# Will this change to a Trainium2 kernel pass its check?

The kernel runs 3 model parts in a row (w2v, aftf, olmo1) on the 8 cores of one Trainium2 chip. It is written with Tile and Bass and kept as a source tree under src/, which a build step joins into one file. The check builds it, runs it in the instruction-level simulator with the race detector on, and compares the outputs with a reference. The source before the change passes.

## The change

~~~diff
--- a/src/aftf/enter.py
+++ b/src/aftf/enter.py
@@ -8,7 +8,7 @@
     with section(K, "enter_aftf") as s:
         ready = norms.mean_var(s, nc, sc)
         s.dve.wait(norms.rstd(s, nc, sc, EPS, a["power"][0:64, 0:1], ready))
-        s.dve.tick(norms.normalize(nc, a["zg2"][:, :], x[:, :], sc))
+        s.pool.wait(s.dve.tick(norms.normalize(nc, a["zg2"][:, :], x[:, :], sc)))
         s.pool.tick(nc.gpsimd.tensor_tensor(out=a["xC"][:, :], in0=x[:, :], in1=a["bo2"][:, :], op=ALU.add))
         s.last(s.dve, x, a["zg2"], a["stg2"])
         s.last(s.pool, x, a["xC"], a["bo2"], a["power"])
--- a/src/aftf/plan.py
+++ b/src/aftf/plan.py
@@ -3,9 +3,9 @@
 PLAN = {
     "pos": (42 * KB, (128, 4, 512), BF16, 6, 9),
     "nearT": (156 * KB + 256, (128, 1280), BF16, 0, 10),
-    "wq2": (22 * KB, (128, 8, 128), BF16, 8, 10),
-    "wk2": (24 * KB, (128, 8, 128), BF16, 8, 10),
-    "wv2": (20 * KB, (128, 8, 128), BF16, 8, 10),
+    "wq2": (22 * KB, (128, 8, 128), BF16, 6, 10),
+    "wk2": (24 * KB, (128, 8, 128), BF16, 6, 10),
+    "wv2": (20 * KB, (128, 8, 128), BF16, 6, 10),
     "wup2": (26 * KB, (128, 8, 512), BF16, 8, 14),
     "wdn2": (34 * KB, (128, 4, 1024), BF16, 8, 14),
     "wo2": (70 * KB, (128, 8, 1024), BF16, 8, 12),
@@ -30,7 +30,7 @@
     "bo2": (199 * KB, (64, 1024), BF16, 5, 8),
     "bd2": (201 * KB, (64, 1024), BF16, 5, 15),
     "vec2": (197 * KB + 160, (128, 40), F32, 0, 15),
-    "rows2": (32 * KB + 256, (1, 4992), BF16, 1, 7),
+    "rows2": (32 * KB + 256, (1, 4992), BF16, 0, 5),
     "stg2": (197 * KB + 512, (128, 3, 16), F32, 4, 15),
     "negmax": (198 * KB + 512, (128, 8), F32, 0, 10),
     "bkrow": (198 * KB + 128, (1, 128), BF16, 0, 10),
--- a/src/olmo1/plan.py
+++ b/src/olmo1/plan.py
@@ -1,7 +1,7 @@
 from src.common.types import BF16, F32
 KB = 1024
 AT = {"gate00": 0, "gate01": 8, "up00": 46, "up01": 54, "gate10": 16, "gate11": 86, "up10": 8, "up11": 54}
-SPAN = {"gate00": (3, 15), "up00": (3, 15), "gate01": (3, 12), "up01": (3, 11), "gate10": (13, 16), "up10": (13, 16), "gate11": (13, 16), "up11": (12, 16)}
+SPAN = {"gate00": (3, 15), "up00": (3, 15), "gate01": (3, 6), "up01": (3, 6), "gate10": (13, 16), "up10": (8, 16), "gate11": (13, 16), "up11": (8, 16)}
 DOWN = {"dn00": (70, 13), "dn01": (78, 13), "dn10": (165, 16), "dn11": (26, 16)}
 PLAN = {
     **{n: (o * KB, (128, 8, 512), BF16, *SPAN[n]) for n, o in AT.items()},
--- a/src/schedule.py
+++ b/src/schedule.py
@@ -29,55 +29,56 @@
     load.entered(K)
     consts.make(K)
     qkv.zeros(K)
-    load_(K, "late_rows", load.late_rows(K))
+    load_(K, "late_rows", load.late_rows(K) + aftf_load.rows(K))
     K.read_rank()
     with exchange.round_of(K, 6, "h0_1", "mixA_d", "mixB_d", "hA_d", "pA_d0", "pA_d1"):
         w2v_enter.rows_first(K)
         gather(K, "h0_1", "h0_s")
         both = attend.Attend(K, (w2v.A, w2v.B))
-        rest = qkv.Rest(K, load.project(K) + load.kept(K) + load.after(K) + load.up(K))
+        rest = qkv.Rest(K, load.project(K) + load.kept(K) + load.after(K) + load.up(K) + olmo1_load.vectors(K))
         attend.steps(K, both, 12, rest, head=lambda s: w2v_enter.tiles(K, s))
         scatter(K, "mixA_d", "mixA_s")
-        attend.steps(K, both, 5, rest, kept=attend.FLIPS)
-        project.matmuls(K, A, aftf_load.rows(K) + olmo1_load.gate_up(K, "up00"))
+        attend.steps(K, both, 5, rest, kept=attend.FLIPS, loads=olmo1_load.gate_up(K, "up00", "up01"))
+        project.matmuls(K, A, olmo1_load.gate_up(K, "gate00", "gate01"))
         project.statistics(K, A)
+        aftf_load.columns(K)
         project.norm(K, A)
         project.columns(K, A)
         gather(K, "hA_d", "hA_s")
         project.bias(K, A)
-        attend.steps(K, both, 7, rest)
+        attend.steps(K, both, 7)
         tables.load(K, ACTF.Gelu_apprx_tanh)
-        mlp.run(K, A, range(4), loads=load.down(K) + olmo1_load.vectors(K) + aftf_load.positions(K) + olmo1_load.gate_up(K, "up01"))
-        mlp.run(K, A, downs=range(4))
+        olmo1_load.cast(K)
+        fold = olmo1_fold.Fold(K, 0)
+        olmo1_fold.steps(K, fold)
+        mlp.run(K, A, range(4), loads=load.down(K) + aftf_load.positions(K) + aftf_load.early(K) + aftf_load.after(K))
+        mlp.run(K, A, downs=range(4), dve=False)
         scatter(K, "pA_d0", "pA_s0")
-        mlp.run(K, A, downs=range(4, 8))
+        mlp.run(K, A, downs=range(4, 8), dve=False)
         pA = scatter(K, "pA_d1", "pA_s1", later=True)
         attend.steps(K, both, 4)
-        aftf_load.columns(K)
         pA()
         scatter(K, "mixB_d", "mixB_s")
     with exchange.round_of(K, 5, "x1_d", "hB_d", "mix2_d", "h2_d0", "h2_d1"):
-        finish.run(K, A, ("stg2", 0), aftf_load.early(K) + aftf_load.after(K))
+        finish.run(K, A, ("stg2", 0), olmo1_load.gate_up(K, "up11", "up10"))
         enter.run(K, a["yA"])
         project.columns(K, aftf_groups.ENTER)
         x1 = gather(K, "x1_d", "x1_s", later=True)
         project.matmuls(K, B)
         near.weigh(K)
         project.statistics(K, B)
+        near.flip(K)
         project.norm(K, B)
         project.columns(K, B)
-        near.flip(K)
-        olmo1_load.cast(K)
         x1()
         gather(K, "hB_d", "hB_s")
         project.bias(K, B)
-        warm.run(K, 5)
-        mix.run(K, aftf_load.late(K) + olmo1_load.gate_up(K, "gate00"))
+        mix.run(K, aftf_load.late(K))
         scatter(K, "mix2_d", "mix2_s")
-        fold = olmo1_fold.Fold(K, 0)
+        fold = olmo1_fold.Fold(K, 1)
         olmo1_fold.steps(K, fold, 8)
         mlp.run(K, B, (0, 1))
-        project.matmuls(K, P, aftf_load.mlp(K) + olmo1_load.gate_up(K, "gate01"))
+        project.matmuls(K, P, aftf_load.mlp(K))
         project.statistics(K, P)
         project.norm(K, P)
         mlp.run(K, B, (2,))
@@ -85,11 +86,10 @@
             project.columns(K, p)
             gather(K, p.hd, p.h)
         project.bias(K, P)
-        olmo1_fold.steps(K, fold)
         mlp.run(K, B, (3,), (0, 1), dve=False)
     with exchange.round_of(K, 7, "p2_0_d0", "p2_0_d1", "z3_d", "pB_d0", "pB_d1", "y0_root", "y1_root0"):
         stores.send_stripes(K, a["y0_root"], w2v.A.stripes, a["yA"])
-        mlp.run(K, C, range(4), range(4), loads=olmo1_load.gate_up(K, "up11", "up10", "gate10"))
+        mlp.run(K, C, range(4), range(4), loads=olmo1_load.gate_up(K, "gate10"))
         scatter(K, "p2_0_d0", "p2_0_s0")
         mlp.run(K, C, downs=range(4, 8))
         scatter(K, "p2_0_d1", "p2_0_s1")
@@ -103,7 +103,7 @@
         mlp.run(K, D, range(4))
         down.residual(K)
         tables.load(K, ACTF.Silu)
-        olmo1_fold.steps(K, olmo1_fold.Fold(K, 1))
+        olmo1_fold.steps(K, fold)
         warm.run(K, 3)
         z3()
         scatter(K, "pB_d0", "pB_s0")
--- a/src/w2v/attend.py
+++ b/src/w2v/attend.py
@@ -114,12 +114,14 @@
         step = nc.vector.tensor_scalar(out=dst, in0=src, scalar1=a["vec1"][:, BV : BV + 1], scalar2=None, op0=ALU.add)
     s.last(s.dve, mixed, a["vec1"], a.pair[2])
     return s.dve.tick(step)
-def steps(K, attend, n, rest=None, kept=FLIPS[:1], head=None):
+def steps(K, attend, n, rest=None, kept=FLIPS[:1], head=None, loads=()):
     with section(K, f"attend{attend.i}") as s:
         if head:
             head(s)
         attend.into(s)
-        for _ in range(n):
+        for i in range(n):
             attend.step(rest)
+            if i == 0:
+                K.stream.put(K, s, loads, (s.pe, s.pe.n))
     assert len(attend.copied) == len(attend.flipped) or attend.flipped[-1][1] in kept, "the transposes of a paused unit would be lost"
 
--- a/src/w2v/plan.py
+++ b/src/w2v/plan.py
@@ -3,7 +3,7 @@
 PLAN = {
     **{f"xt{t}": ((46 + 2 * t) * KB, (128, 1024), BF16, 0, 0) for t in range(5)},
     "xe1": (56 * KB, (80, 1024), BF16, 0, 0),
-    "sq": (33 * KB, (128, 4, 1024), BF16, 0, 0),
+    "sq": (147 * KB + 512, (128, 4, 1024), BF16, 0, 0),
     "h0_s": (58 * KB, (128, 8, 80), BF16, 0, 1),
     "h0_0": (0, (128, 8, 640), BF16, 0, 2),
     "h0_1": (10 * KB, (128, 8, 640), BF16, 0, 2),
--- a/src/w2v/qkv.py
+++ b/src/w2v/qkv.py
@@ -38,8 +38,8 @@
 def parity(cols, odd):
     return cols.rearrange("p (i two) -> p i two", two=2)[:, :, odd]
 class Rest:
-    CHUNKS = {2: (1, 1), 3: (1, 1), 4: (1, 1), 5: (2, 1), 6: (1, 1), 7: (1, 0), 12: (3, 0), 13: (0, 1), 14: (0, 1), 15: (0, 1)}
-    WARM = {0: 3, 1: 7, 7: 1, 9: 2, 10: 3, 13: 2, 14: 2, 15: 2, 16: 3, **{i: 3 for i in range(17, 24)}}
+    CHUNKS = {2: (2, 1), 3: (2, 1), 4: (2, 1), 5: (2, 1), 12: (3, 0), 13: (0, 1), 14: (0, 1), 15: (0, 1)}
+    WARM = {0: 3, 1: 7, 6: 2, 7: 2, 9: 2, 10: 3, 13: 2, 14: 2, 15: 2, 16: 5}
     NEEDS = (5, 11, 12)
     def __init__(self, K, loads):
         self.K, self.h0, self.h1, self.marks, self.loads = K, K.A["h0_0"], K.A["h0_1"], [], loads
@@ -53,7 +53,7 @@
         if not place and i in self.NEEDS:
             s.pe.wait(*self.marks)
         if place == 2 and i in self.WARM:
-            bank = 7 if 7 < i < 12 or i > 16 else 5
+            bank = 7 if 5 < i < 12 else 5
             s.pe.wait(*self.free[bank])
             warm.matmuls(K, K.A.bank(bank), self.WARM[i])
             s.last(s.pe, K.A["ident"], K.A.pair[bank // 2])
~~~

## Review

The change moves loads, casts, folds and memory spans. In what order do the rounds, loads and sections of src/schedule.py stand before the change?

~~~text
$ cat -n src/schedule.py | sed -n '1,80p'
1	from src.aftf import enter, mix, near
2	from src.aftf import groups as aftf_groups
3	from src.aftf import load as aftf_load
4	from src.aftf import plan as aftf_plan
5	from src.common import arena, consts, exchange, finish, mlp, project, stores, tables, warm
6	from src.common.context import Kernel
7	from src.common.types import ACTF
8	from src.olmo1 import down, gateup
9	from src.olmo1 import enter as olmo1_enter
10	from src.olmo1 import fold as olmo1_fold
11	from src.olmo1 import load as olmo1_load
12	from src.olmo1 import plan as olmo1_plan
13	from src.w2v import attend, load, qkv
14	from src.w2v import enter as w2v_enter
15	from src.w2v import config as w2v
16	from src.w2v import plan as w2v_plan
17	from src.w2v.groups import GROUP
18	PLAN = {**consts.PLAN, **w2v_plan.PLAN, **aftf_plan.PLAN, **olmo1_plan.PLAN}
19	def run(tc, ins, outs):
20	    nc = tc.nc
21	    with nc.sbuf_tensor("arena", [128, arena.SIZE // 4], arena.F32) as slab:
22	        K = Kernel(tc, ins, outs, arena.Arena(nc, slab, PLAN))
23	        with tc.manual_schedule():
24	            stages(K)
25	def stages(K):
26	    a, load_ = K.A, K.stream.issue
27	    A, B, (C, D), P = GROUP["A"], GROUP["B"], aftf_groups.STRIPES, aftf_groups.PROJECT
28	    load_(K, "first", load.first(K))
29	    load.entered(K)
30	    consts.make(K)
31	    qkv.zeros(K)
32	    load_(K, "late_rows", load.late_rows(K))
33	    K.read_rank()
34	    with exchange.round_of(K, 6, "h0_1", "mixA_d", "mixB_d", "hA_d", "pA_d0", "pA_d1"):
35	        w2v_enter.rows_first(K)
36	        gather(K, "h0_1", "h0_s")
37	        both = attend.Attend(K, (w2v.A, w2v.B))
38	        rest = qkv.Rest(K, load.project(K) + load.kept(K) + load.after(K) + load.up(K))
39	        attend.steps(K, both, 12, rest, head=lambda s: w2v_enter.tiles(K, s))
40	        scatter(K, "mixA_d", "mixA_s")
41	        attend.steps(K, both, 5, rest, kept=attend.FLIPS)
42	        project.matmuls(K, A, aftf_load.rows(K) + olmo1_load.gate_up(K, "up00"))
43	        project.statistics(K, A)
44	        project.norm(K, A)
45	        project.columns(K, A)
46	        gather(K, "hA_d", "hA_s")
47	        project.bias(K, A)
48	        attend.steps(K, both, 7, rest)
49	        tables.load(K, ACTF.Gelu_apprx_tanh)
50	        mlp.run(K, A, range(4), loads=load.down(K) + olmo1_load.vectors(K) + aftf_load.positions(K) + olmo1_load.gate_up(K, "up01"))
51	        mlp.run(K, A, downs=range(4))
52	        scatter(K, "pA_d0", "pA_s0")
53	        mlp.run(K, A, downs=range(4, 8))
54	        pA = scatter(K, "pA_d1", "pA_s1", later=True)
55	        attend.steps(K, both, 4)
56	        aftf_load.columns(K)
57	        pA()
58	        scatter(K, "mixB_d", "mixB_s")
59	    with exchange.round_of(K, 5, "x1_d", "hB_d", "mix2_d", "h2_d0", "h2_d1"):
60	        finish.run(K, A, ("stg2", 0), aftf_load.early(K) + aftf_load.after(K))
61	        enter.run(K, a["yA"])
62	        project.columns(K, aftf_groups.ENTER)
63	        x1 = gather(K, "x1_d", "x1_s", later=True)
64	        project.matmuls(K, B)
65	        near.weigh(K)
66	        project.statistics(K, B)
67	        project.norm(K, B)
68	        project.columns(K, B)
69	        near.flip(K)
70	        olmo1_load.cast(K)
71	        x1()
72	        gather(K, "hB_d", "hB_s")
73	        project.bias(K, B)
74	        warm.run(K, 5)
75	        mix.run(K, aftf_load.late(K) + olmo1_load.gate_up(K, "gate00"))
76	        scatter(K, "mix2_d", "mix2_s")
77	        fold = olmo1_fold.Fold(K, 0)
78	        olmo1_fold.steps(K, fold, 8)
79	        mlp.run(K, B, (0, 1))
80	        project.matmuls(K, P, aftf_load.mlp(K) + olmo1_load.gate_up(K, "gate01"))
~~~

The schedule's order up to line 80 is known. Which tiles does src/w2v/plan.py place, and does the new place of sq meet any of them?

~~~text
$ cat -n src/w2v/plan.py | sed -n '1,70p'
1	from src.common.types import BF16, F32
2	KB = 1024
3	PLAN = {
4	    **{f"xt{t}": ((46 + 2 * t) * KB, (128, 1024), BF16, 0, 0) for t in range(5)},
5	    "xe1": (56 * KB, (80, 1024), BF16, 0, 0),
6	    "sq": (33 * KB, (128, 4, 1024), BF16, 0, 0),
7	    "h0_s": (58 * KB, (128, 8, 80), BF16, 0, 1),
8	    "h0_0": (0, (128, 8, 640), BF16, 0, 2),
9	    "h0_1": (10 * KB, (128, 8, 640), BF16, 0, 2),
10	    "wq1": (121 * KB, (128, 8, 128), BF16, 0, 2),
11	    "wk1": (123 * KB, (128, 8, 128), BF16, 0, 2),
12	    "wv1": (125 * KB, (128, 8, 128), BF16, 0, 2),
13	    "vT": (190 * KB, (128, 640), BF16, 1, 2),
14	    "qA": (135 * KB, (128, 512), BF16, 0, 6),
15	    "qB": (136 * KB, (128, 768), BF16, 0, 6),
16	    "kT0": (137 * KB + 512, (128, 1280), BF16, 0, 5),
17	    "kT1": (159 * KB, (128, 1280), BF16, 0, 5),
18	    "v": (140 * KB, (128, 10, 128), BF16, 0, 6),
19	    "p0": (142 * KB + 512, (128, 640), BF16, 2, 6),
20	    "p1": (142 * KB + 1792, (128, 640), BF16, 2, 6),
21	    "p2": (142 * KB + 3072, (128, 640), BF16, 2, 6),
22	    "p3": (142 * KB + 4352, (128, 640), BF16, 2, 6),
23	    **{f"pT{i}": ((181 * KB, 147 * KB + 512)[i // 2] + 4480 * (i % 2), (128, 5, 448), BF16, 2, 6) for i in range(4)},
24	    "wo1": (70 * KB, (128, 8, 1024), BF16, 0, 7),
25	    "wup1": (86 * KB, (128, 8, 512), BF16, 0, 9),
26	    "wdn1": (94 * KB, (128, 4, 1024), BF16, 0, 11),
27	    "xA": (102 * KB, (64, 1024), F32, 0, 8),
28	    "xB": (106 * KB, (96, 1024), F32, 0, 13),
29	    "xAb": (110 * KB, (64, 1024), BF16, 0, 5),
30	    "xBb": (195 * KB, (96, 1024), BF16, 0, 9),
31	    "mixA_s": (114 * KB, (128, 8, 64), BF16, 2, 4),
32	    "mixA_d": (115 * KB, (128, 8, 64), BF16, 0, 4),
33	    "mixB_s": (116 * KB, (128, 8, 96), BF16, 3, 7),
34	    "mixB_d": (117 * KB + 512, (128, 8, 96), BF16, 0, 7),
35	    "hA_s": (121 * KB, (128, 8, 64), BF16, 4, 6),
36	    "hB_s": (122 * KB, (128, 8, 96), BF16, 7, 9),
37	    "hA_d": (127 * KB, (128, 8, 512), BF16, 0, 6),
38	    "hB_d": (143 * KB, (128, 8, 768), BF16, 7, 9),
39	    "hidA": (159 * KB, (128, 4, 512), BF16, 6, 6),
40	    "hidB": (159 * KB, (128, 4, 768), BF16, 9, 11),
41	    **{f"pA_s{h}": (165 * KB + 4096 * h, (128, 8, 256), BF16, 6, 8) for h in range(2)},
42	    **{f"pA_d{h}": (173 * KB + 4096 * h, (128, 8, 256), BF16, 0, 8) for h in range(2)},
43	    **{f"pB_s{h}": (181 * KB + 6144 * h, (128, 8, 384), BF16, 11, 13) for h in range(2)},
44	    **{f"pB_d{h}": (143 * KB + 6144 * h, (128, 8, 384), BF16, 11, 13) for h in range(2)},
45	    "yA": (193 * KB, (64, 1024), BF16, 8, 10),
46	    "yB": (195 * KB, (96, 1024), BF16, 13, 14),
47	    "rows0": (22 * KB, (1, 2304), BF16, 0, 0),
48	    "rows1": (27 * KB, (1, 2688), BF16, 0, 1),
49	    "vec0": (198 * KB + 576, (128, 18), F32, 0, 2),
50	    "vec1": (197 * KB, (128, 40), F32, 0, 13),
51	    "bo1": (66 * KB, (1, 1024), BF16, 0, 7),
52	    "bd1": (68 * KB, (96, 1024), BF16, 0, 13),
53	    "st1": (62 * KB + 512, (128, 6, 16), F32, 0, 1),
54	    "stg1": (197 * KB + 768, (128, 2, 16), F32, 4, 13),
55	    "att1": (63 * KB, (128, 24, 4), F32, 2, 6),
56	    "zg": (64 * KB, (96, 1024), BF16, 4, 7),
57	}
~~~

Where does src/olmo1/plan.py place the gate and up tiles, and what else does it hold?

~~~text
$ cat -n src/olmo1/plan.py | sed -n '1,60p'
1	from src.common.types import BF16, F32
2	KB = 1024
3	AT = {"gate00": 0, "gate01": 8, "up00": 46, "up01": 54, "gate10": 16, "gate11": 86, "up10": 8, "up11": 54}
4	SPAN = {"gate00": (3, 15), "up00": (3, 15), "gate01": (3, 12), "up01": (3, 11), "gate10": (13, 16), "up10": (13, 16), "gate11": (13, 16), "up11": (12, 16)}
5	DOWN = {"dn00": (70, 13), "dn01": (78, 13), "dn10": (165, 16), "dn11": (26, 16)}
6	PLAN = {
7	    **{n: (o * KB, (128, 8, 512), BF16, *SPAN[n]) for n, o in AT.items()},
8	    **{n: (o * KB, (128, 2, 2048), BF16, since, 17) for n, (o, since) in DOWN.items()},
9	    **{f"ft0{i}": ((16 + i) * KB, (128, 512), BF16, 6, 12) for i in range(3)},
10	    **{f"ft1{i}": ((102 + i) * KB, (128, 512), BF16, 9, 16) for i in range(3)},
11	    "z3_s": (67 * KB, (128, 8, 32), BF16, 15, 16),
12	    "z3_d": (135 * KB, (128, 8, 256), BF16, 11, 16),
13	    **{f"hid3_s{q}": ((62 + q) * KB, (128, 2, 256), BF16, 16, 17) for q in range(4)},
14	    "sg0": (193 * KB, (128, 256), F32, 16, 16),
15	    "sg1": (194 * KB, (128, 256), F32, 16, 16),
16	    "y1T": (66 * KB, (128, 256), BF16, 15, 17),
17	    "p3_s0": (102 * KB, (128, 8, 384), BF16, 17, 17),
18	    "p3_s1": (114 * KB, (128, 8, 128), BF16, 17, 17),
19	    "p3_d0": (127 * KB, (128, 8, 384), BF16, 16, 17),
20	    "p3_d1": (133 * KB, (128, 8, 128), BF16, 16, 17),
21	    "y3T0": (67 * KB, (128, 384), BF16, 17, 17),
22	    "y3T1": (66 * KB + 512, (128, 128), BF16, 17, 17),
23	    "y3_0": (121 * KB, (32, 1536), BF16, 17, 17),
24	    "y3_1": (124 * KB, (32, 512), BF16, 17, 17),
25	    "vec3": (197 * KB + 320, (128, 16), F32, 0, 15),
26	    "vec3_b": (197 * KB + 384, (128, 16), BF16, 0, 5),
27	}
~~~

The plans give offsets: rows2 at 32 KB+256 and old sq at 33 KB, new sq at 147 KB+512, where pT2 lies from 2. vec3_b is marked 0 to 5. How does the arena use the spans?

~~~text
$ cat -n src/common/arena.py | sed -n '1,29p'
1	from src.common.types import BF16, F32
2	SIZE = 207 * 1024
3	PAIRS = 4
4	ROOT = {"y0_root": [1280, 1024], "y1_root0": [256, 1024], "y1_root1": [256, 1024], "y2_root0": [256, 1536], "y2_root1": [256, 512]}
5	def width(shape, dtype):
6	    n = 4 if dtype == F32 else 2
7	    for d in shape[1:]:
8	        n *= d
9	    return n
10	def check(plan):
11	    rows = [(o, o + width(s, t), a, b, n) for n, (o, s, t, a, b) in plan.items()]
12	    for i, (lo, hi, a, b, n) in enumerate(rows):
13	        assert hi <= SIZE and lo % 32 == 0, f"{n} ends at {hi}"
14	        for lo2, hi2, a2, b2, n2 in rows[:i]:
15	            assert hi <= lo2 or hi2 <= lo or b < a2 or b2 < a, f"{n} and {n2} share bytes in stages {max(a, a2)}..{min(b, b2)}"
16	class Arena:
17	    def __init__(self, nc, slab, plan):
18	        check(plan)
19	        base = nc.lookup_mloc(slab).addr
20	        self.t = {n: nc.alloc_sbuf_tensor_at(n, list(s), t, offset=base + o) for n, (o, s, t, _, _) in plan.items()}
21	        for name, shape in ROOT.items():
22	            self.t[name] = nc.dram_tensor(name, shape, BF16)
23	        self.pair = [nc.alloc_psum_tensor(f"pair{i}", [128, 2, 512], F32) for i in range(PAIRS)]
24	    def __getitem__(self, name):
25	        return self.t[name]
26	    def bank(self, i):
27	        return self.pair[i // 2][:, i % 2, :]
28	    def half(self, i):
29	        return self.pair[i // 2][:, i % 2, :].bitcast(BF16)
~~~

How does src/olmo1/fold.py read gate, up and the cast vector, and which tiles does it write?

~~~text
$ cat -n src/olmo1/fold.py | sed -n '1,37p'
1	from src.common.section import section
2	from src.common.types import ALU
3	class Fold:
4	    def __init__(self, K, c):
5	        self.K, self.c, self.i, self.scaled, self.added = K, c, 0, [], []
6	        self.todo = [(w, k) for w in ("up", "gate") for k in range(8)]
7	    def into(self, s):
8	        self.s = s
9	    def step(self):
10	        if self.i < len(self.todo):
11	            self.scaled.append(self.scale(*self.todo[self.i]))
12	        if 0 < self.i <= len(self.todo):
13	            self.add(*self.todo[self.i - 1])
14	        self.i += 1
15	    def scale(self, w, k):
16	        s, a, nc = self.s, self.K.A, self.K.nc
17	        high, g, t = a[f"{w}{self.c}1"], a["vec3"], a[f"ft{self.c}{self.i % 3}"]
18	        s.last(s.dve, high, g, t)
19	        s.dve.wait(*self.added[-2:-1])
20	        return s.dve.tick(nc.vector.tensor_scalar(out=t[:, :], in0=high[:, k, :], scalar1=g[:, 8 + k : 9 + k], scalar2=None, op0=ALU.mult))
21	    def add(self, w, k):
22	        s, a, nc = self.s, self.K.A, self.K.nc
23	        low, g, t = a[f"{w}{self.c}0"], a["vec3"], a[f"ft{self.c}{(self.i - 1) % 3}"]
24	        s.dve.wait(self.scaled[self.i - 1])
25	        s.last(s.dve, low, g, t)
26	        w_, gain = low[:, k, :], g[:, k : k + 1]
27	        step = nc.vector.scalar_tensor_tensor(out=w_, in0=w_, scalar=gain, in1=t[:, :], op0=ALU.mult, op1=ALU.add)
28	        self.added.append(s.dve.tick(step))
29	def steps(K, fold, n=None):
30	    left = len(fold.todo) + 1 - fold.i
31	    n = left if n is None else min(n, left)
32	    if not n:
33	        return
34	    with section(K, f"fold{fold.c}{fold.i}") as s:
35	        fold.into(s)
36	        for _ in range(n):
37	            fold.step()
~~~

How does src/w2v/qkv.py run Rest, its loads and its warm matmuls, and which bank does each touch?

~~~text
$ cat -n src/w2v/qkv.py | sed -n '1,80p'
1	from src.common import warm
2	from src.common.types import ACTF, ALU
3	from src.w2v.config import BLOCK
4	from src.w2v.load import BK, BQ
5	def features(K, ps, w, cols):
6	    for k in range(8):
7	        step = K.nc.tensor.matmul(ps, lhsT=K.A[w][:, k, :], rhs=cols(k), start=k == 0, stop=k == 7)
8	    return step
9	def values(K, ps, cols):
10	    for k in range(8):
11	        step = K.nc.tensor.matmul(ps, lhsT=cols(k), rhs=K.A["wv1"][:, k, :], start=k == 0, stop=k == 7)
12	    return step
13	def zeros(K):
14	    for e in range(2):
15	        K.nc.gpsimd.memset(K.A[f"kT{e}"][64 - 64 * e : 128 - 64 * e, :], 0.0)
16	def keys(K, s, clock, c, n, ps, full):
17	    nc = K.nc
18	    clock.wait(full)
19	    for e in range(2):
20	        kT, rows = K.A[f"kT{e}"], slice(64 * e, 64 * e + 64)
21	        out, bias = kT[rows, c : c + n], K.A["vec0"][rows, BK : BK + 1]
22	        if clock is s.act:
23	            step = nc.scalar.activation(out=out, in_=ps[rows, :], func=ACTF.Identity, bias=bias)
24	        else:
25	            step = nc.vector.tensor_scalar(out=out, in0=ps[rows, :], scalar1=bias, scalar2=None, op0=ALU.add)
26	        s.last(clock, kT, K.A["vec0"])
27	    return clock.tick(step)
28	def queries(K, s, g, c, n, ps, full):
29	    q, b = K.A["q" + g], K.A["vec0"][:, BQ : BQ + 1]
30	    s.dve.wait(full)
31	    s.last(s.dve, q, K.A["vec0"])
32	    return s.dve.tick(K.nc.vector.tensor_scalar(out=q[:, c : c + n], in0=ps, scalar1=b, scalar2=0.125, op0=ALU.add, op1=ALU.mult))
33	def valued(K, s, clock, t, n, ps, full):
34	    clock.wait(full)
35	    s.last(clock, K.A["v"])
36	    copy = K.nc.scalar.copy if clock is s.act else K.nc.vector.tensor_copy
37	    return clock.tick(copy(K.A["v"][:, t : t + n, :], ps.rearrange("p (t f) -> p t f", f=128)))
38	def parity(cols, odd):
39	    return cols.rearrange("p (i two) -> p i two", two=2)[:, :, odd]
40	class Rest:
41	    CHUNKS = {2: (1, 1), 3: (1, 1), 4: (1, 1), 5: (2, 1), 6: (1, 1), 7: (1, 0), 12: (3, 0), 13: (0, 1), 14: (0, 1), 15: (0, 1)}
42	    WARM = {0: 3, 1: 7, 7: 1, 9: 2, 10: 3, 13: 2, 14: 2, 15: 2, 16: 3, **{i: 3 for i in range(17, 24)}}
43	    NEEDS = (5, 11, 12)
44	    def __init__(self, K, loads):
45	        self.K, self.h0, self.h1, self.marks, self.loads = K, K.A["h0_0"], K.A["h0_1"], [], loads
46	        self.free = {5: [], 7: []}
47	        self.pieces = self.all()
48	    def go(self, s, i, place):
49	        K, self.s = self.K, s
50	        n = self.CHUNKS.get(i, (0, 0))[place] if place < 2 else 0
51	        for _ in range(n):
52	            next(self.pieces)
53	        if not place and i in self.NEEDS:
54	            s.pe.wait(*self.marks)
55	        if place == 2 and i in self.WARM:
56	            bank = 7 if 7 < i < 12 or i > 16 else 5
57	            s.pe.wait(*self.free[bank])
58	            warm.matmuls(K, K.A.bank(bank), self.WARM[i])
59	            s.last(s.pe, K.A["ident"], K.A.pair[bank // 2])
60	    def project(self, bank, cols, w, tokens, by, block=1):
61	        ps = self.K.A.bank(bank)[:, cols]
62	        self.s.pe.wait(*self.free[bank])
63	        for k in range(8):
64	            step = self.K.nc.tensor.matmul(ps, lhsT=self.K.A[w][:, k, :], rhs=tokens(k), start=k == 0, stop=k == 7)
65	            if k < 7 and k % by == by - 1:
66	                yield
67	        self.full = self.s.pe.tick(step)
68	        self.s.last(self.s.pe, self.K.A[w], self.K.A[f"h0_{block}"])
69	    def ready(self, bank, mark):
70	        self.free[bank] = [mark]
71	        self.s.last(mark[0], self.K.A.pair[bank // 2])
72	        self.marks.append(mark)
73	    def all(self):
74	        K, h0, h1 = self.K, self.h0, self.h1
75	        first, rest = (lambda k: h1[:, :, 80 * k : 80 * k + 64]), (lambda k: h1[:, :, 80 * k + 64 : 80 * k + 80])
76	        five, seven = K.A.bank(5), K.A.bank(7)
77	        yield from self.project(7, slice(0, 512), "wk1", first, 2)
78	        K.stream.put(K, self.s, self.loads, self.full)
79	        self.ready(7, keys(K, self.s, self.s.act, BLOCK, 512, seven, self.full))
80	        yield
~~~

Spans are only asserted. Hazards: warm on bank 7, fold order. What is the pieces' order?

~~~text
$ cat -n src/w2v/qkv.py | sed -n '76,115p'
76	        five, seven = K.A.bank(5), K.A.bank(7)
77	        yield from self.project(7, slice(0, 512), "wk1", first, 2)
78	        K.stream.put(K, self.s, self.loads, self.full)
79	        self.ready(7, keys(K, self.s, self.s.act, BLOCK, 512, seven, self.full))
80	        yield
81	        yield from self.project(5, slice(0, 128), "wk1", rest, 8)
82	        yield
83	        yield from self.project(5, slice(128, 320), "wq1", lambda k: self.some(k, 1), 8)
84	        keys(K, self.s, self.s.dve, BLOCK + 512, 128, five[:, 0:128], self.full)
85	        self.ready(5, queries(K, self.s, "A", 320, 192, five[:, 128:320], self.full))
86	        yield
87	        yield from self.project(7, slice(0, 512), "wv1", first, 2)
88	        self.transposed(7, seven, 0, 512)
89	        yield
90	        yield from self.project(5, slice(0, 128), "wv1", rest, 8)
91	        self.transposed(5, five[:, 0:128], 512, 128)
92	        yield
93	        s, vT, ps = self.s, K.A["vT"], K.A.half(7)[:, 0:640]
94	        s.pe.wait(*self.free[5], *self.free[7])
95	        for t in range(5):
96	            step = K.nc.tensor.transpose(ps[:, 128 * t : 128 * t + 128], vT[:, 128 * t : 128 * t + 128], K.A["ident"][:, :])
97	        s.last(s.pe, vT, K.A["ident"])
98	        s.last(s.act, vT)
99	        self.ready(7, valued(K, s, s.act, 5, 5, ps, s.pe.tick(step)))
100	        yield
101	        yield from self.project(7, slice(0, 320), "wq1", lambda k: parity(h0[:, k, :], 0), 3, block=0)
102	        self.ready(7, queries(K, self.s, "B", 0, 320, seven[:, 0:320], self.full))
103	        yield
104	        yield from self.project(7, slice(0, 192), "wq1", lambda k: self.some(k, 0), 8)
105	        yield
106	        yield from self.project(7, slice(192, 320), "wq1", lambda k: h1[:, 6:8, 80 * k : 80 * k + 64], 8)
107	        yield
108	        yield from self.project(7, slice(320, 448), "wq1", rest, 8)
109	        self.ready(7, queries(K, self.s, "B", 320, 448, seven[:, 0:448], self.full))
110	        yield
111	    def some(self, k, odd):
112	        return self.h1[:, 0:6, 80 * k : 80 * k + 64].rearrange("p r (i two) -> p r i two", two=2)[:, :, :, odd]
113	    def transposed(self, bank, ps, c, n):
114	        self.s.act.wait(self.full)
115	        self.ready(bank, self.s.act.tick(self.K.nc.scalar.copy(self.K.A["vT"][:, c : c + n], ps)))
~~~

The moved sq is at 147 KB+512, where pT2 lies too: does src/w2v/enter.py use sq in its tiles, which run in the same section as the attention steps?

~~~text
$ cat -n src/w2v/enter.py | sed -n '1,78p'
1	from src.common import norms, vectors, warm
2	from src.common.section import section
3	from src.common.types import ACTF, ALU
4	from src.w2v import qkv
5	from src.w2v.config import D, EPS
6	from src.w2v.load import BA, EARLY_COLUMNS, GA, LATE_COLUMNS
7	ROWS, X = 80, 5
8	GROUPS = ((0, 1), (2, 3), (4,))
9	def rows_first(K):
10	    nc, a, st = K.nc, K.A, K.A["st1"]
11	    with section(K, "enter_w2v") as s:
12	        early, late = a.bank(7)[:, 0:18], a.bank(6)[:, 0:21]
13	        warm.matmuls(K, a.bank(5), 6)
14	        columns = s.pe.tick(vectors.flip(K, early, a["rows0"], EARLY_COLUMNS))
15	        sums = sums_of(K, s, 3)
16	        for t in (0, 1):
17	            ready = norms.stats(s, nc, a[f"xt{t}"], st[:, t, :])
18	        for t in (0, 1):
19	            ready = norms.mean_var(s, nc, st[:, t, :], ready)
20	        first = norms.rstd(s, nc, st[:, 0:2, :], EPS, a["power"][:, 0:2], ready)
21	        norms.mean_var(s, nc, st[:, 2, :], norms.stats(s, nc, a["xt2"], st[:, 2, :]))
22	        flipped = [flip(K, s, t, normalize(K, s, t, first)) for t in (0, 1)]
23	        s.dve.wait(columns)
24	        s.act.wait(s.dve.tick(nc.vector.tensor_copy(a["vec0"][:, :], early)))
25	        columns = s.pe.tick(vectors.flip(K, late, a["rows1"], LATE_COLUMNS))
26	        warm.matmuls(K, a.bank(5), 4)
27	        sc = st[0:ROWS, X, :]
28	        rows = norms.stats(s, nc, a["xe1"], sc)
29	        rows = norms.rstd(s, nc, sc, EPS, a["power"][0:ROWS, 0:1], norms.mean_var(s, nc, sc, rows))
30	        done = {0: emptied(K, s, 0, flipped[-1])}
31	        second = norms.rstd(s, nc, st[:, 2:4, :], EPS, a["power"][:, 0:2], norms.moments(s, nc, st[:, 3, :], D, sums))
32	        sums = sums_of(K, s, 4)
33	        s.dve.wait(columns)
34	        late = s.dve.tick(nc.vector.tensor_copy(a["vec1"][:, 0:21], late))
35	        s.dve.wait(rows)
36	        x = s.dve.tick(norms.normalize(nc, a["xe1"][:, :], a["xe1"][:, :], sc))
37	        keys = keys_of(K, s, 0, done[0])
38	        normal = [normalize(K, s, t, second) for t in (2, 3)]
39	        s.pe.wait(late)
40	        sent = row_columns(K, s, x)
41	        biased(K, s, 0, keys)
42	        s.last(s.pe, a["rows0"], a["rows1"], a["ones"], a["ident"], a["xe1"], a["h0_0"], a["wk1"], a["xt0"], a["xt1"], a.pair[2])
43	        s.last(s.pool, st, a["power"])
44	        s.free(normal[-1], a["xt0"], a["xt1"], a["xt2"], a["xt3"])
45	        s.free(sums, a["sq"], a["xt3"], a["xt4"])
46	        for mark in done[0]:
47	            s.free(mark, a["h0_0"], a.pair[0])
48	        for e in (s.act, s.dve):
49	            s.last(e, a["vec0"], st, a.pair[3])
50	        s.last(s.dve, a["vec1"])
51	        s.last(s.act, a.pair[2])
52	def tiles(K, s):
53	    nc, a, st = K.nc, K.A, K.A["st1"]
54	    third = norms.rstd(s, nc, st[:, 4:5, :], EPS, a["power"][:, 0:1], norms.moments(s, nc, st[:, 4, :], D))
55	    flipped = [flip(K, s, t) for t in (2, 3)]
56	    asked = queries_of(K, s, 0)
57	    stored = [values_of(K, s, t, 6) for t in (0, 1)]
58	    done = emptied(K, s, 1, flipped[-1])
59	    last, asked = normalize(K, s, 4, third), asking(K, s, 0, asked)
60	    stored = qkv.valued(K, s, s.act, 0, 2, a.bank(6)[:, 0:256], stored[-1])
61	    flipped = flip(K, s, 4, last)
62	    keys, more = keys_of(K, s, 1, done), queries_of(K, s, 1, asked)
63	    done = emptied(K, s, 2, flipped)
64	    taken, asked = biased(K, s, 1, keys), asking(K, s, 1, more)
65	    more = [values_of(K, s, t, 7) for t in (2, 3)]
66	    keys, asks = keys_of(K, s, 2, [taken, *done]), queries_of(K, s, 2, asked)
67	    more = qkv.valued(K, s, s.act, 2, 2, a.bank(7)[:, 0:256], more[-1])
68	    taken, asked = biased(K, s, 2, keys), asking(K, s, 2, asks)
69	    stored = qkv.valued(K, s, s.dve, 4, 1, a.bank(6)[:, 0:128], values_of(K, s, 4, 6, stored))
70	    s.pe.wait(more, taken, asked)
71	    s.last(s.pe, a["ident"], a["h0_0"], *(a[f"w{n}1"] for n in "qkv"), *(a[f"xt{t}"] for t in (2, 3, 4)))
72	    s.last(s.pool, st, a["power"])
73	    for e in (s.act, s.dve):
74	        s.last(e, a["h0_0"], a["vec0"], *a.pair)
75	    s.last(s.dve, st, a["xt4"])
76	    return more, taken, asked, stored
77	def sums_of(K, s, t):
78	    x, junk, sc = K.A[f"xt{t}"], K.A["sq"][:, 2 * (t % 2) : 2 * (t % 2) + 2, :], K.A["st1"][:, t, :]
~~~

The round and its transfers are open. Which engine and semaphores does src/common/exchange.py use, and when does it grant a peer the right to write?

~~~text
$ cat -n src/common/exchange.py | sed -n '1,40p'
1	from contextlib import contextmanager
2	from concourse import mybir
3	from concourse.replica_groups import get_cc_xor_peer_info
4	from src.common.section import whole
5	from src.common.types import CORES, GROUPS
6	@contextmanager
7	def round_of(K, transfers, *filled):
8	    outs = [whole(K.A[n]) for n in filled]
9	    with K.tc.collective(replica_groups=GROUPS, shared_outs=outs, sems=transfers) as cc:
10	        K.round = (cc, iter(cc.sems))
11	        yield
12	        assert next(K.round[1], None) is None, "the round has transfers left"
13	def send(K, dst, src, later, **how):
14	    cc, sems = K.round
15	    arrived = next(sems)
16	    with K.nc.named_scope("send_" + src.tensor.name):
17	        inc = cc.remote_dma_broadcast_einops(dst, src, remote_sem=arrived, **how)
18	        if later:
19	            return lambda: cc.wait_inc(arrived, inc, acquire=[dst], block_collective=True)
20	        cc.wait_inc(arrived, inc, acquire=[dst])
21	def gather(K, dst, src, later=False):
22	    flat = src if len(src.shape) == 2 else src.rearrange("p k t -> p (k t)")
23	    return send(K, dst, flat, later, repeat="R p c -> S p R c")
24	def scatter(K, dst, src, later=False):
25	    return send(K, dst, src, later, rearrange="R p S c -> S p R c")
26	def to_root(K, dst, parts, queue):
27	    cc, sems = K.round
28	    arrived = next(sems)
29	    for place, src in parts(0):
30	        queue.dma_start(out=place, in_=src)
31	    for arm in K.tc.SwitchCoreId([mybir.EngineType.Pool], n=128):
32	        rank = arm.logical % CORES
33	        if rank:
34	            peer = get_cc_xor_peer_info(arm.logical, rank)
35	            for place, src in parts(rank):
36	                cc.remote_dma(place, src, remote_sem=arrived, pid=peer.peer_pid, routing_id=peer.peer_routing_id, dma_engine_mask=peer.peer_dma_mask)
37	        else:
38	            masks = [get_cc_xor_peer_info(arm.logical + r, r).peer_dma_mask for r in range(1, CORES)]
39	            cc.wait_entry_barrier(synchronizes=[whole(dst)])
40	            cc.wait_inc(arrived, len(parts(0)) * sum(m.bit_count() for m in masks), acquire=[whole(dst)])
~~~

sq is freed before attend0. gate01 (8 KB) and ft00 (16 KB) now overwrite gathered h0_1 inside its round: where do docs rule on shared_outs?

~~~text
$ grep -rnE shared_outs docs
(library or docs, not printed)
~~~

The grep points to trainium-docs/programming-models/02-tile.md line 87, in its part on bytes that a later tile pool reuses, by which the signal that allows other cores' writes into a tile has to list that tile, in its release= or in shared_outs of tc.collective (nc.gpsimd.remote_sem_update also takes synchronizes=). What do these pages say of the tiles listed in done=?

~~~text
$ cat -n docs/trainium-docs/programming-models/02-tile.md | sed -n '70,149p'
(library or docs, not printed)
~~~

Lines 135 to 147 say that each key of done= names a semaphore value, counted from the section's entry, at which the body no longer uses the tiles listed there; for a tile listed under more than one key, every one of those values has to be reached. What are the remaining rules of done=?

~~~text
$ cat -n docs/trainium-docs/programming-models/02-tile.md | sed -n '149,185p'
(library or docs, not printed)
~~~

Line 154 of 02-tile.md says that, with done=, tensors that alloc_sbuf_tensor_at placed on shared bytes under different names count as aliases, except one for which the kernel builds its own SBTensorHandle, and that Tile orders accesses to aliases between bodies and where a body begins or ends. Project A's banks, vectors.py and mix.py were not read. Does the check bear out that the changed kernel passes?

## Verdict

1. The change moves loads, folds, sq and rows2, and speeds up Rest's pieces. With done=, Tile orders accesses to tensors placed by alloc_sbuf_tensor_at on shared bytes under different names (unless the kernel builds its own SBTensorHandle for one) at section edges, and what comes after a section and depends on its use of a listed tile is held until that tile's value (02-tile.md 153-154), so moves between sections likely keep their waits.
2. sq at 147 KB+512 shares bytes with pT2. It is used in rows_first and freed at the sums mark (enter.py 45, 77-78), before attend0. rows2 ends at 32.25+9.75=42 KB, where pos starts.
3. gate01 and ft00 to ft02 overwrite h0_1 inside its round. Its gather has been waited for and the last Rest readers are listed (qkv.py 68). up01 reaches h0_s in the same round as before.
4. gate01/up01 end at 6 and up10/up11 start at 8 on their bytes; fold 0 reads the old pair first and lists it (fold.py 18). Fold 1 pauses after eight steps; gate10 loads before it resumes.
5. Rest: both tables give 18 chunks. Piece 12 ends at step 5; warm on bank 7 at steps 6 and 7 waits on free[7]. Rest's keys and A's queries are issued by step 3, before NEEDS 5; values are waited for at 11.
6. SP's new wait in attend.steps follows PE ticks issued earlier in the same section, so no cycle was found.
7. Heaviest risk: step 3, closed by alias ordering. Open: project A's banks, vectors.py and mix.py, unread, likely harmless.

Forecast: passes.

## The check

~~~text
tile_stack_w2v_aftf_olmo1.py: 39 modules, 1454 lines
Relative error of output 0 in the simulator: 3.680e-03
Relative error of output 1 in the simulator: 4.888e-03
Relative error of output 2 in the simulator: 5.939e-03
1 passed
~~~

## What the pass rests on

The check printed 1 passed, with errors up to 5.939e-03. The new warm entry at step 6 writes bank 7 one step after piece 12's ACT read. Which operands and waits does src/common/warm.py have?

~~~text
$ cat -n src/common/warm.py | sed -n '1,10p'
1	from src.common.section import section
2	def matmuls(K, ps, n):
3	    ident = K.A["ident"]
4	    for _ in range(n):
5	        step = K.nc.tensor.matmul(ps, lhsT=ident[:, :], rhs=ident[:, :].unsqueeze(1).broadcast_to([128, 4, 128]), start=True, stop=True)
6	    return step
7	def run(K, n):
8	    with section(K, "warm") as s:
9	        s.pe.tick(matmuls(K, K.A.bank(7), n))
10	        s.last(s.pe, K.A["ident"], K.A.pair[3])
~~~

How do lines 40 to 60 of src/w2v/qkv.py stand in the changed source, and is the wait before the warm matmuls one line?

~~~text
$ cat -n src/w2v/qkv.py | sed -n '40,60p'
40	class Rest:
41	    CHUNKS = {2: (2, 1), 3: (2, 1), 4: (2, 1), 5: (2, 1), 12: (3, 0), 13: (0, 1), 14: (0, 1), 15: (0, 1)}
42	    WARM = {0: 3, 1: 7, 6: 2, 7: 2, 9: 2, 10: 3, 13: 2, 14: 2, 15: 2, 16: 5}
43	    NEEDS = (5, 11, 12)
44	    def __init__(self, K, loads):
45	        self.K, self.h0, self.h1, self.marks, self.loads = K, K.A["h0_0"], K.A["h0_1"], [], loads
46	        self.free = {5: [], 7: []}
47	        self.pieces = self.all()
48	    def go(self, s, i, place):
49	        K, self.s = self.K, s
50	        n = self.CHUNKS.get(i, (0, 0))[place] if place < 2 else 0
51	        for _ in range(n):
52	            next(self.pieces)
53	        if not place and i in self.NEEDS:
54	            s.pe.wait(*self.marks)
55	        if place == 2 and i in self.WARM:
56	            bank = 7 if 5 < i < 12 else 5
57	            s.pe.wait(*self.free[bank])
58	            warm.matmuls(K, K.A.bank(bank), self.WARM[i])
59	            s.last(s.pe, K.A["ident"], K.A.pair[bank // 2])
60	    def project(self, bank, cols, w, tokens, by, block=1):
~~~

warm.py matmuls holds no wait of its own, and line 57 of src/w2v/qkv.py is one line that stands alone before the call. Does the change's warm at step 6 rest on line 57 to keep it off piece 12's values in bank 7?

Line 57 of src/w2v/qkv.py holds PE until free[bank] is reached. With the change, piece 12 ends at step 5 place 1 with an ACT copy of v out of bank 7, and WARM writes bank 7 at step 6. Without line 57 the warm matmuls should overwrite bank 7 while ACT may still read it, a data race.

~~~diff
--- a/src/w2v/qkv.py
+++ b/src/w2v/qkv.py
@@ -54,7 +54,6 @@
             s.pe.wait(*self.marks)
         if place == 2 and i in self.WARM:
             bank = 7 if 5 < i < 12 else 5
-            s.pe.wait(*self.free[bank])
             warm.matmuls(K, K.A.bank(bank), self.WARM[i])
             s.last(s.pe, K.A["ident"], K.A.pair[bank // 2])
     def project(self, bank, cols, w, tokens, by, block=1):
~~~

The build should succeed and the race detector should stop the run with a RaceCondition on pair3, likely between a PE matmul of the warm call in section attend0 and the ACT copy into v.

~~~text
tile_stack_w2v_aftf_olmo1.py: 39 modules, 1453 lines
E   concourse.bass_interp.WorkerRaceCondition: Worker process crashed during simulation: 1 (exit code 1), 2 (exit code 1), 3 (exit code 1), 4 (exit code 1), 5 (exit code 1), 6 (exit code 1), 7 (exit code 1), 8 (exit code 1)
E   Worker 1 raised bass_rust.PsumBankConflict: PSUM bank conflict (core 0): Activation READ(pair3) and the earlier PE WRITE(pair3) both use PSUM bank 7, partitions 0-31, and nothing orders them: the earlier instruction is PE instruction #278 and engine Activation is only synchronized with PE instructions through #264. Two engines may not access one 2048-byte PSUM bank within the same 32-partition quadrant at the same time, reads included and whether or not their bytes overlap (here partitions 0-127 on PE and 0-127 on Activation): the bank is one single-ported RAM per partition and the hardware does not arbitrate. On trn2 the NEFF runs to completion and NRT reports TRAINIUM_NC_ERROR_TYPE_PSUM_COLLISION (NRT_EXEC_COMPLETED_WITH_ERR, code 1004), a colliding read can return corrupted data and a colliding Activation or DVE write is mostly dropped; measured for every pairing of a PE write, an Activation read or write and a DVE read or write in one block, clean across quadrants and across banks. Order the two with a semaphore wait, or put them on different banks. (neuron-cc's scheduler fen
E   Prior Instruction I-865 :  PE Matmult out=[dt.float32@pair3_set+512:[[1024, 128], [1, 512]]] in=[dt.bfloat16@timed_kernel/ident_94_set:[[128, 128], [0, 4], [1, 128]], dt.bfloat16@timed_kernel/ident_94_set:[[128, 128], [1, 128]]] start_tensor_calc=True stop_tensor_calc=True tile_size=(128, 128) tile_position=(0, 0)  layer=timed_kernel/attend0
E   Current Instruction I-839 : ACT TensorCopy wait:S[steps_tensor]>=34 out=[dt.bfloat16@timed_kernel/v_117_set+640:[[1280, 128], [1, 640]]] in=[dt.bfloat16@pair3_set+1024:[[2048, 128], [1, 640]]]  update:S[steps_scalar]++1 layer=timed_kernel/attend0
E   Prior WRITE AP: PhysicalAccessPattern(ap=[[1024, 128], [1, 512]], offset=512, dtype=dt.float32, dynamic_ap_info=None, memref='pair3', memsetref='pair3_set', shape_register=None, bass_ap=None)
E   Current READ AP: PhysicalAccessPattern(ap=[[2048, 128], [1, 640]], offset=1024, dtype=dt.bfloat16, dynamic_ap_info=None, memref='pair3', memsetref='pair3_set', shape_register=None, bass_ap=None)
E   Prior Instruction Traceback:
E     File "test_sim_stack_w2v_aftf_olmo1.py", line 1161, in test_tile_stack_w2v_aftf_olmo1
E       _rtest()
E     File "test_sim_stack_w2v_aftf_olmo1.py", line 867, in test_tile_stack_w2v_aftf_olmo1
E       _ret = tile_stack_w2v_aftf_olmo1_kernel(tc, ins, outs)
E     File "src/main.py:6, in tile_stack_w2v_aftf_olmo1_kernel
E       schedule__run(tc, ins, outs)
E     File "src/schedule.py:24, in schedule__run
E       schedule__stages(K)
E     File "src/schedule.py:39, in schedule__stages
E       w2v_attend__steps(K, both, 12, rest, head=lambda s: w2v_enter__tiles(K, s))
E     File "src/w2v/attend.py:123, in w2v_attend__steps
E       attend.step(rest)
E     File "src/w2v/attend.py:50, in step
E       rest.go(s, i, 2)
E     File "src/w2v/qkv.py:57, in go
E       common_warm__matmuls(K, K.A.bank(bank), self.WARM[i])
E     File "src/common/warm.py:5, in common_warm__matmuls
E       step = K.nc.tensor.matmul(ps, lhsT=ident[:, :], rhs=ident[:, :].unsqueeze(1).broadcast_to([128, 4, 128]), start=True, stop=True)
E   Current Instruction Traceback:
E     File "test_sim_stack_w2v_aftf_olmo1.py", line 1161, in test_tile_stack_w2v_aftf_olmo1
E       _rtest()
E     File "test_sim_stack_w2v_aftf_olmo1.py", line 867, in test_tile_stack_w2v_aftf_olmo1
E       _ret = tile_stack_w2v_aftf_olmo1_kernel(tc, ins, outs)
E     File "src/main.py:6, in tile_stack_w2v_aftf_olmo1_kernel
E       schedule__run(tc, ins, outs)
E     File "src/schedule.py:24, in schedule__run
E       schedule__stages(K)
E     File "src/schedule.py:39, in schedule__stages
E       w2v_attend__steps(K, both, 12, rest, head=lambda s: w2v_enter__tiles(K, s))
E     File "src/w2v/attend.py:123, in w2v_attend__steps
E       attend.step(rest)
E     File "src/w2v/attend.py:44, in step
E       rest.go(s, i, 1)
...
E       self.ready(7, w2v_qkv__valued(K, s, s.act, 5, 5, ps, s.pe.tick(step)))
E     File "src/w2v/qkv.py:37, in w2v_qkv__valued
E       return clock.tick(copy(K.A["v"][:, t : t + n, :], ps.rearrange("p (t f) -> p t f", f=128)))
E   (The other workers' errors are in this exception's `raised`, and on stderr.)
1 failed
~~~

## Why

In src/w2v/qkv.py the changed CHUNKS make piece 12 end at step 5, where ACT copies bank 7 into v, and the changed WARM writes bank 7 at step 6. Line 57 makes PE wait for free[bank], which for bank 7 then holds that copy's mark. The changed kernel passed; without line 57 it failed in attend0 with a PsumBankConflict on pair3, between a warm matmul and that copy. The runs do not isolate what makes the other moves safe, such as sq, rows2, the gate loads and the folds.

To carry away: before the change and with it, the wait on free[bank] stood ahead of Rest's warm matmuls and the kernel passed; with that wait gone from the changed kernel, nothing ordered PE's write and ACT's read of bank 7.

Read before the verdict: src/schedule.py:1-80, src/w2v/plan.py:1-70, src/olmo1/plan.py:1-60, src/common/arena.py:1-29, src/olmo1/fold.py:1-37, src/w2v/qkv.py:1-80, src/w2v/qkv.py:76-115, src/w2v/enter.py:1-78, src/common/exchange.py:1-40, docs/trainium-docs/programming-models/02-tile.md:70-149, docs/trainium-docs/programming-models/02-tile.md:149-185.
